# Will this change to a Trainium2 kernel pass its check?

The kernel runs 3 model parts in a row (tinystar, lstm, stablelm) on the 8 cores of one Trainium2 chip. It is written with Tile and Bass and kept as a source tree under src/, which a build step joins into one file. The check builds it, runs it in the instruction-level simulator with the race detector on, and compares the outputs with a reference. The source before the change passes.

## The change

~~~diff
--- a/src/common/order.py
+++ b/src/common/order.py
@@ -46,8 +46,8 @@
             for other, n in self.credits.pop(one, ()):
                 lane.wait(other, n)
     def arrived(self, lane, tensor):
-        if tensor.name in self.arrivals:
-            lane.wait(*self.arrivals[tensor.name])
+        for dma, n in self.arrivals.get(tensor.name, ()):
+            lane.wait(dma, n)
     def load(self, lane, out, in_, *tensors, engine=None):
         n = lane.mark((engine or self.lanes.nc.sync).dma_start(out=out, in_=in_), 16)
         if tensors:
--- a/src/common/stream.py
+++ b/src/common/stream.py
@@ -38,6 +38,6 @@
             for out, in_ in load.copies:
                 s.load(lane, out, in_)
             s.done(lane, load.tensor)
-            s.arrivals[load.tensor.name] = (lane, lane.n)
+            s.arrivals.setdefault(load.tensor.name, []).append((lane, lane.n))
             self.sent += 1
 
--- a/src/duet.py
+++ b/src/duet.py
@@ -39,21 +39,20 @@
         heads.spread(s, self.arena, self.c, self.sl, n)
     def pieces(self):
         return (
-            (self.second_drive, self.own_inputs(0), self.turn(2), self.by_step(2), self.by_step(3), self.pump(1)),
-            (self.own_inputs(1), self.drive(1, range(4)), self.turn(2), self.pump(2)),
-            (self.project(0), self.first_rows, self.turn(2), self.by_step(4), self.pump(1)),
-            (self.by_step(5), self.own_inputs(2), self.drive(2, range(4)), self.statistics, self.turn(2), self.pump(1)),
-            (self.turned, self.by_step(6), self.turn(2), self.pump(1)),
-            (self.by_step(7), self.own_inputs(3), self.drive(3, range(4)), self.qkv(0), self.pump(1)),
-            (self.qkv(1), self.project(1), self.turn(1), self.pump(2)),
-            (self.spread, self.project(2), self.turn(2), self.pump(2)),
+            (self.pump(1), self.second_drive, self.own_inputs(0), self.turn(3), self.by_step(2), self.by_step(3)),
+            (self.pump(1), self.own_inputs(1), self.drive(1, range(4)), self.turn(3)),
+            (self.pump(1), self.project(0), self.first_rows, self.turn(4), self.by_step(4)),
+            (self.pump(1), self.by_step(5), self.own_inputs(2), self.drive(2, range(4)), self.statistics, self.turn(3)),
+            (self.pump(1), self.turned, self.by_step(6), self.turn(4)),
+            (self.pump(1), self.by_step(7), self.own_inputs(3), self.drive(3, range(4)), self.qkv(0), self.turn(2)),
+            (self.pump(1), self.qkv(1), self.project(1), self.turn(4)),
+            (self.pump(1), self.spread, self.project(2), self.turn(5)),
         )
     def run(self, x, send_outputs):
         lanes, arena, c, ls, sl = self.lanes, self.arena, self.c, self.ls, self.sl
         start.turned(lanes, arena, c, ls, x, self.exchange)
         start.start_state(lanes, arena, c, ls)
         with Section(lanes, "wait") as s:
-            self.stream.pump(s, 3)
             self.keys.turn(s, 4)
         for n, pieces in enumerate(self.pieces()):
             steps.run(lanes, arena, c, ls, n, self.exchange, pieces)
@@ -62,8 +61,8 @@
             if n == 3:
                 norm.power(lanes, c, sl)
         with Section(lanes, "last_rows") as s:
+            self.stream.pump(s, len(self.stream.loads) - self.stream.sent)
             self.keys.turn(s, 32 - self.keys.next)
-            self.stream.pump(s, 1)
             self.project(3)(s)
         send_outputs()
         with Section(lanes, "decode") as s:
@@ -74,17 +73,17 @@
             for g in range(4):
                 d.rows(g)
                 d.top(g)
-                d.weigh(g)
                 if g:
                     d.spread(g - 1)
-                    d.mix(g - 1)
-                if g == 2:
-                    d.new_weights(0)
-                    d.finish(0)
+                d.weigh(g)
             d.spread(3)
-            d.mix(3)
-            d.new_weights(1)
-            d.finish(1)
+            for half in range(2):
+                for g in (2 * half, 2 * half + 1):
+                    d.mix(g)
+                d.new_weights(half)
+                for g in (2 * half, 2 * half + 1):
+                    d.take(g)
+                d.finish(half)
         for half in range(2):
             self.exchange.gather(sl.mixall[:, :, :, half * 64:half * 64 + 64], sl.mixt[half][:], "R p u b -> S p R u b")
         output.run(lanes, arena, sl)
--- a/src/schedule.py
+++ b/src/schedule.py
@@ -19,12 +19,12 @@
 def all_loads(ins, c, ts, ls, sl):
     first, second = tinystar_load.loads(ins, ts, 0), tinystar_load.loads(ins, ts, 1)
     keys = stablelm_load.cache(sl.keys, ins["stablelm_k_past"])
-    values = stablelm_load.cache(sl.values, ins["stablelm_v_past"])
+    values = stablelm_load.cache(sl.values, ins["stablelm_v_past"], 2)
     w_q, w_k, w_v, w_o = stablelm_load.weights(ins, sl)
     slots = ts.slots.tensors
     w_back, w_in, h0a, h0b, c0, *rest = lstm_load.loads(ins, c, ls)
     start = [w_v.over(slots[6]), w_in.over(slots[0]), w_back.over(slots[1]), h0a.over(slots[0]), h0b.over(slots[1]), c0.over(slots[6]), *rest]
-    return [*first, *second[:3], *keys[:2], *second[3:9], w_q, w_k, *second[9:], *start, *keys[2:], *values, w_o]
+    return [*first, *second[:3], *second[3:9], w_q, w_k, *keys[:2], *second[9:], *keys[2:5], *start, *keys[5:], *values, w_o]
 def run(tc, ins, outs):
     nc = tc.nc
     arena, lanes = Arena(nc), Lanes(tc)
--- a/src/stablelm/attend.py
+++ b/src/stablelm/attend.py
@@ -23,13 +23,16 @@
         s.done(s.pe, p.qx, self.arena.pairs[g // 2], *p.keys[2 * g:2 * g + 2])
     def rows(self, g):
         s, nc, p = self.s, self.nc, self.p
-        s.dve.wait(s.pe, self.scored[g])
         src = self.arena.bank(g).rearrange("p (b r h s) -> p h r s b", r=2, h=HEADS, s=2)
-        out = p.turned[:, g, :].rearrange("p (r s k) -> p r s k", r=2, s=2)
-        for h in range(HEADS):
+        out = p.quarters[:, g, :].rearrange("p (r s b) -> p r s b", r=2, s=2)
+        for h, (lane, do) in enumerate(((s.act, nc.scalar.copy), (s.dve, nc.vector.tensor_copy)) * 2):
             rows = slice(h * PER, (h + 1) * PER)
-            s.dve.mark(nc.vector.transpose(out[rows], src[rows, h]))
-        s.done(s.dve, self.arena.pairs[g // 2])
+            lane.wait(s.pe, self.scored[g])
+            lane.mark(do(out[rows], src[rows, h]))
+            s.done(lane, p.quarters, self.arena.pairs[g // 2])
+        s.dve.wait(s.act, s.act.n)
+        s.dve.wait_self()
+        s.dve.mark(nc.vector.transpose(p.turned[:, g, :], p.quarters[:, g, :]))
     def top(self, g):
         s, nc, p = self.s, self.nc, self.p
         base = p.stat[:, 1, g:g + 1]
@@ -54,17 +57,22 @@
         s.dve.mark(nc.vector.tensor_scalar(p.weights[:, g, :], p.weights[:, g, :], col(4), None, Alu.mult))
         s.dve.mark(nc.vector.tensor_tensor(col(5), col(2), col(4), Alu.mult))
         s.dve.wait_self()
-        src = p.weights[:, g, :].rearrange("p (r s k) -> p r s k", r=2, s=2)
+        s.dve.mark(nc.vector.transpose(p.back[:, g, :], p.weights[:, g, :]))
+        s.dve.wait_self()
+        src = p.back[:, g, :].rearrange("p (r s b) -> p r s b", r=2, s=2)
         out = p.px[g][:].rearrange("p b r (h s) -> p h r s b", s=2)
-        for h in range(HEADS):
+        for h, (lane, do) in enumerate(((s.act, nc.scalar.copy), (s.dve, nc.vector.tensor_copy)) * 2):
             rows = slice(h * PER, (h + 1) * PER)
-            self.spreads[g] = s.dve.mark(nc.vector.transpose(out[rows, h], src[rows]))
-        s.done(s.act, p.turned, p.stat, p.weights)
-        s.done(s.dve, p.turned, p.stat, p.weights, p.px[g])
+            lane.wait(s.dve, s.dve.n if lane is s.act and h == 0 else 0)
+            n = lane.mark(do(out[rows, h], src[rows]))
+            self.spreads.setdefault(g, {})[lane] = n
+        s.done(s.act, p.turned, p.stat, p.weights, p.back, p.px[g])
+        s.done(s.dve, p.turned, p.stat, p.weights, p.back, p.px[g])
     def mix(self, g):
         s, nc, p = self.s, self.nc, self.p
         s.claim(s.pe, 4 + g)
-        s.pe.wait(s.dve, self.spreads[g])
+        for lane, n in self.spreads[g].items():
+            s.pe.wait(lane, n)
         ps = self.arena.bank(4 + g)[:, 0:8 * PER]
         for b in range(g * PER, (g + 1) * PER):
             values, at = p.values[b // CHUNK], b % PER * 8
@@ -72,16 +80,18 @@
             for pair in range(2):
                 last = nc.tensor.matmul(ps[:, at:at + 8], lhsT=values[:, b % CHUNK, pair * P:(pair + 1) * P], rhs=p.px[g][:, b % PER, pair, :],
                                         start=at == 0 and pair == 0, stop=b % PER == PER - 1 and pair == 1, skip_group_check=True)
-        n = s.pe.mark(last)
-        src = ps.rearrange("p (b h s) -> p s h b", h=HEADS, s=2)
+        self.mixed[g] = s.pe.mark(last)
+        s.done(s.pe, p.px[g], self.arena.pairs[2 + g // 2], *p.values[2 * g:2 * g + 2])
+    def take(self, g):
+        s, nc, p = self.s, self.nc, self.p
+        src = self.arena.bank(4 + g)[:, 0:8 * PER].rearrange("p (b h s) -> p s h b", h=HEADS, s=2)
         counts = []
         for t, (lane, do) in enumerate(((s.act, nc.scalar.copy), (s.dve, nc.vector.tensor_copy))):
-            lane.wait(s.pe, n)
+            lane.wait(s.pe, self.mixed[g])
             rows = slice(t * E, (t + 1) * E)
             counts.append((lane, lane.mark(do(p.m1[rows, :, g * PER:(g + 1) * PER], src[rows, t]))))
             s.done(lane, p.m1, self.arena.pairs[2 + g // 2])
         self.taken[g] = counts
-        s.done(s.pe, p.px[g], self.arena.pairs[2 + g // 2], *p.values[2 * g:2 * g + 2])
     def new_weights(self, half):
         rows = slice(half * 64, half * 64 + 64)
         self.s.dve.wait_self()
--- a/src/stablelm/load.py
+++ b/src/stablelm/load.py
@@ -29,9 +29,10 @@
     s.dve.mark(nc.vector.tensor_copy(p.vec[:], ps))
     s.done(s.pe, p.rows, arena.pairs[bank // 2])
     s.done(s.dve, p.vec, p.cs, p.cs16, p.stack, p.place, p.quarter, c.ident, arena.pairs[bank // 2])
-def cache(tensors, src):
-    chunk = lambda i: src[CHUNK * i:CHUNK * (i + 1)].rearrange("b h (hi lo) e -> (h hi) b (lo e)", lo=4)
-    return [Load(t, (t[:], chunk(i))) for i, t in enumerate(tensors)]
+def cache(tensors, src, parts=1):
+    n = CHUNK // parts
+    view = lambda b: src[b:b + n].rearrange("b h (hi lo) e -> (h hi) b (lo e)", lo=4)
+    return [Load(t, (t[:, k * n:(k + 1) * n, :], view(CHUNK * i + k * n))) for i, t in enumerate(tensors) for k in range(parts)]
 def weights(ins, p):
     view = lambda name: ins["stablelm_w_" + name].rearrange("(k p) n -> p k n", p=P)
     return [Load(t, (t[:], view(name))) for t, name in zip((*p.w, p.w_o), "qkvo")]
--- a/src/stablelm/plan.py
+++ b/src/stablelm/plan.py
@@ -34,7 +34,9 @@
         self.qx = early.take("sl_qx", [P, BATCH, 8], BF16)
         self.xn = arena.region("act", skip=43904).take("sl_xn", [P, HALF], BF16)
         late = arena.region("act", skip=12 * KB)
+        self.quarters = late.take("sl_quarters", [P, GROUPS, P], F32)
         self.turned = late.take("sl_turned", [P, GROUPS, P], F32)
+        self.back = late.take("sl_back", [P, GROUPS, P], BF16)
         self.weights = late.take("sl_weights", [P, GROUPS, P], BF16)
         self.px = [late.take(f"sl_px{g}", [P, PER, 2, 8], BF16) for g in range(GROUPS)]
         self.y2all = late.take("sl_y2all", [P, 8, OWN], BF16)
--- a/src/tinystar/layers.py
+++ b/src/tinystar/layers.py
@@ -7,12 +7,12 @@
         exchange.gather(p.kvall[l][:], p.kv[:])
         if l == 0:
             start.later(lanes, arena, c, p, ins, gap, vectors)
-        attend.run(lanes, arena, c, p, l, stream, (7, 8)[l])
+        attend.run(lanes, arena, c, p, l, stream, (7, 10)[l])
         if l == 0:
             start.second_vectors(lanes, arena, c, p)
             lanes.nc.gpsimd.memset(p.qt[E:E + 1, :, :], 0.0)
             between()
         else:
             before_last()
-        ffn.run(lanes, arena, c, p, l, stream, ((1, 6), (1, 10))[l])
+        ffn.run(lanes, arena, c, p, l, stream, ((1, 4), (1, 16))[l])
 
~~~

## Review

The diff adds the tiles sl_quarters and sl_back to the region late in src/stablelm/plan.py, which moves the tiles taken after them from that region. Which tiles share the act region, at which offsets, and does late skip only 12 KB?

~~~text
$ cat -n src/stablelm/plan.py | sed -n '1,62p'
1	from src.common.types import BF16, F32, P
2	from src.stablelm.config import BATCH, CHUNK, GROUPS, HALF, HEADS, KT, OWN, PER, ROT, RUN
3	KB = 1024
4	VALUES = (("ring", 18 * KB), ("ring", 27 * KB), ("ring", 36 * KB), ("ring", 45 * KB), ("raw", 0), ("raw", 8 * KB), ("ring", 54 * KB), ("ring", 0))
5	class Plan:
6	    def __init__(self, arena):
7	        const = arena.region("const", skip=14 * KB + 512)
8	        self.rows = const.take("sl_rows", [2 * KT, P], BF16)
9	        self.vec = const.take("sl_vec", [P, 2 * KT], F32)
10	        self.bias = const.take("sl_bias", [1, 3 * OWN], BF16)
11	        self.cs16 = const.take("sl_cs16", [P, 4, ROT], BF16)
12	        self.cs = const.take("sl_cs", [P, 4, ROT], F32)
13	        self.stack = const.take("sl_stack", [P, OWN // HEADS], BF16)
14	        self.place = const.take("sl_place", [P, PER], F32)
15	        self.quarter = const.take("sl_quarter", [P, GROUPS], F32)
16	        raw = arena.region("raw")
17	        self.w = [raw.take(f"sl_w{n}", [P, KT, OWN], BF16) for n in "qk"]
18	        self.w.append(arena.region("ring", skip=54 * KB).take("sl_wv", [P, KT, OWN], BF16))
19	        self.w_o = arena.region("ring", skip=9 * KB).take("sl_w_o", [P, KT, OWN], BF16)
20	        keys = arena.region("keys")
21	        self.keys = [keys.take(f"sl_k{i}", [P, CHUNK, RUN], BF16) for i in range(BATCH // CHUNK)]
22	        self.values = [arena.region(name, skip=skip).take(f"sl_v{i}", [P, CHUNK, RUN], BF16) for i, (name, skip) in enumerate(VALUES)]
23	        early = arena.region("act")
24	        self.x = early.take("sl_x", [P, 8, P], BF16)
25	        self.xown = early.take("sl_xown", [P, OWN], BF16)
26	        self.st = early.take("sl_st", [P, 2, 6], F32)
27	        self.mv = early.take("sl_mv", [P, 2], F32)
28	        self.rstd = early.take("sl_rstd", [P, 1], F32)
29	        self.stat = early.take("sl_stat", [P, 8, GROUPS], F32)
30	        early = arena.region("act", skip=3 * KB)
31	        self.qkv = early.take("sl_qkv", [P, 3 * OWN], F32)
32	        self.rot = early.take("sl_rot", [P, 2, 8 * 2 * ROT], F32)
33	        self.qd = early.take("sl_qd", [P, HEADS, P], BF16)
34	        self.qx = early.take("sl_qx", [P, BATCH, 8], BF16)
35	        self.xn = arena.region("act", skip=43904).take("sl_xn", [P, HALF], BF16)
36	        late = arena.region("act", skip=12 * KB)
37	        self.turned = late.take("sl_turned", [P, GROUPS, P], F32)
38	        self.weights = late.take("sl_weights", [P, GROUPS, P], BF16)
39	        self.px = [late.take(f"sl_px{g}", [P, PER, 2, 8], BF16) for g in range(GROUPS)]
40	        self.y2all = late.take("sl_y2all", [P, 8, OWN], BF16)
41	        self.ht = arena.region("act", skip=26112).take("sl_ht", [P, KT, P], BF16)
42	        late = arena.region("act", skip=26112)
43	        self.m1 = late.take("sl_m1", [P, HEADS, P], BF16)
44	        self.mix32 = late.take("sl_mix32", [P, OWN], F32)
45	        self.mixb = late.take("sl_mixb", [P, OWN], BF16)
46	        self.mixt = [late.take(f"sl_mixt{i}", [P, 2, P // 2], BF16) for i in range(2)]
47	        self.y2 = late.take("sl_y2", [P, OWN], BF16)
48	        self.conv = late.take("sl_conv", [P, 2, P], F32)
49	        self.mixall = late.take("sl_mixall", [P, 8, 2, P], BF16)
~~~

The look shows that late begins at 12 KB, and that sl_y2all is taken after sl_px, with sl_m1 and sl_ht fixed at 26112; dimension values are not shown. The hunks in src/stablelm/attend.py write those tiles and share copies out between ACT and DVE. How do scores, rows, top, weigh, spread and mix claim and wait for the tiles and banks before the change?

~~~text
$ cat -n src/stablelm/attend.py | sed -n '1,80p'
1	from src.common.types import P, Act, Alu, Axis
2	from src.stablelm.config import CHUNK, E, GROUPS, HEADS, OWN, PER, SCALE
3	from src.stablelm.heads import regroup
4	class Decode:
5	    def __init__(self, s, arena, c, p):
6	        self.s, self.nc, self.arena, self.c, self.p = s, s.lanes.nc, arena, c, p
7	        self.scored, self.turned, self.weighed, self.spreads, self.mixed, self.taken = ({} for _ in range(6))
8	    def prepare(self):
9	        s, p = self.s, self.p
10	        for px in p.px:
11	            s.dve.mark(self.nc.vector.memset(px[:], 0.0))
12	        s.done(s.dve, *p.px)
13	    def scores(self, g):
14	        s, nc, p = self.s, self.nc, self.p
15	        ps = self.arena.bank(g)
16	        for b in range(g * PER, (g + 1) * PER):
17	            keys = p.keys[b // CHUNK]
18	            for pair in range(2):
19	                at = (2 * (b % PER) + pair) * 8
20	                last = nc.tensor.matmul(ps[:, at:at + 8], lhsT=keys[:, b % CHUNK, pair * P:(pair + 1) * P], rhs=p.qx[:, b, :],
21	                                        start=at == 0, stop=at == 504, skip_group_check=True)
22	        self.scored[g] = s.pe.mark(last)
23	        s.done(s.pe, p.qx, self.arena.pairs[g // 2], *p.keys[2 * g:2 * g + 2])
24	    def rows(self, g):
25	        s, nc, p = self.s, self.nc, self.p
26	        s.dve.wait(s.pe, self.scored[g])
27	        src = self.arena.bank(g).rearrange("p (b r h s) -> p h r s b", r=2, h=HEADS, s=2)
28	        out = p.turned[:, g, :].rearrange("p (r s k) -> p r s k", r=2, s=2)
29	        for h in range(HEADS):
30	            rows = slice(h * PER, (h + 1) * PER)
31	            s.dve.mark(nc.vector.transpose(out[rows], src[rows, h]))
32	        s.done(s.dve, self.arena.pairs[g // 2])
33	    def top(self, g):
34	        s, nc, p = self.s, self.nc, self.p
35	        base = p.stat[:, 1, g:g + 1]
36	        s.dve.wait_self()
37	        s.dve.mark(nc.vector.reduce_max(base, p.turned[:, g, :], axis=Axis.X))
38	        s.dve.wait_self()
39	        self.turned[g] = s.dve.mark(nc.vector.tensor_scalar(base, base, p.stat[:, 0, g:g + 1], -SCALE, Alu.max, Alu.mult))
40	    def weigh(self, g):
41	        s, nc, p = self.s, self.nc, self.p
42	        col = lambda i: p.stat[:, i, g:g + 1]
43	        s.act.wait(s.dve, self.turned[g])
44	        s.act.mark(nc.scalar.activation(p.weights[:, g, :], p.turned[:, g, :], Act.Exp, bias=col(1), scale=SCALE, accum_out=col(3)))
45	        self.weighed[g] = s.act.mark(nc.scalar.activation(col(2), col(0), Act.Exp, bias=col(1), scale=SCALE))
46	    def spread(self, g):
47	        s, nc, p = self.s, self.nc, self.p
48	        col = lambda i: p.stat[:, i, g:g + 1]
49	        s.dve.wait(s.act, self.weighed[g])
50	        s.dve.mark(nc.vector.tensor_tensor(col(4), col(3), col(2), Alu.add))
51	        s.dve.wait_self()
52	        s.dve.mark(nc.vector.reciprocal(col(4), col(4)))
53	        s.dve.wait_self()
54	        s.dve.mark(nc.vector.tensor_scalar(p.weights[:, g, :], p.weights[:, g, :], col(4), None, Alu.mult))
55	        s.dve.mark(nc.vector.tensor_tensor(col(5), col(2), col(4), Alu.mult))
56	        s.dve.wait_self()
57	        src = p.weights[:, g, :].rearrange("p (r s k) -> p r s k", r=2, s=2)
58	        out = p.px[g][:].rearrange("p b r (h s) -> p h r s b", s=2)
59	        for h in range(HEADS):
60	            rows = slice(h * PER, (h + 1) * PER)
61	            self.spreads[g] = s.dve.mark(nc.vector.transpose(out[rows, h], src[rows]))
62	        s.done(s.act, p.turned, p.stat, p.weights)
63	        s.done(s.dve, p.turned, p.stat, p.weights, p.px[g])
64	    def mix(self, g):
65	        s, nc, p = self.s, self.nc, self.p
66	        s.claim(s.pe, 4 + g)
67	        s.pe.wait(s.dve, self.spreads[g])
68	        ps = self.arena.bank(4 + g)[:, 0:8 * PER]
69	        for b in range(g * PER, (g + 1) * PER):
70	            values, at = p.values[b // CHUNK], b % PER * 8
71	            s.arrived(s.pe, values)
72	            for pair in range(2):
73	                last = nc.tensor.matmul(ps[:, at:at + 8], lhsT=values[:, b % CHUNK, pair * P:(pair + 1) * P], rhs=p.px[g][:, b % PER, pair, :],
74	                                        start=at == 0 and pair == 0, stop=b % PER == PER - 1 and pair == 1, skip_group_check=True)
75	        n = s.pe.mark(last)
76	        src = ps.rearrange("p (b h s) -> p s h b", h=HEADS, s=2)
77	        counts = []
78	        for t, (lane, do) in enumerate(((s.act, nc.scalar.copy), (s.dve, nc.vector.tensor_copy))):
79	            lane.wait(s.pe, n)
80	            rows = slice(t * E, (t + 1) * E)
~~~

The look shows spread, mix and rows as they were, and rows takes no claim; the text stops at line 80. In attend.py the diff adds take(g) ahead of new_weights and finish. Which banks, tiles and waits do the end of mix, new_weights and finish use, and do they claim banks that mix or take still holds?

~~~text
$ cat -n src/stablelm/attend.py | sed -n '80,140p'
80	            rows = slice(t * E, (t + 1) * E)
81	            counts.append((lane, lane.mark(do(p.m1[rows, :, g * PER:(g + 1) * PER], src[rows, t]))))
82	            s.done(lane, p.m1, self.arena.pairs[2 + g // 2])
83	        self.taken[g] = counts
84	        s.done(s.pe, p.px[g], self.arena.pairs[2 + g // 2], *p.values[2 * g:2 * g + 2])
85	    def new_weights(self, half):
86	        rows = slice(half * 64, half * 64 + 64)
87	        self.s.dve.wait_self()
88	        self.regrouped = regroup(self.s, self.p, self.arena.bank(2 + half), self.p.stat[:, 5, :], self.p.stat[:, 6, :], half, rows)
89	    def finish(self, half):
90	        s, nc, p = self.s, self.nc, self.p
91	        rows = slice(half * 64, half * 64 + 64)
92	        for lane, n in (*self.taken[2 * half], *self.taken[2 * half + 1]):
93	            s.pe.wait(lane, n)
94	        ps = self.arena.bank(half)[rows, 0:OWN]
95	        for h in range(HEADS):
96	            last = nc.tensor.matmul(ps[:, h * E:(h + 1) * E], lhsT=p.m1[:, h, rows], rhs=p.stack[:], start=h == 0, stop=h == 3, skip_group_check=True)
97	        n = s.pe.mark(last)
98	        heads = lambda t: t.rearrange("p (h e) -> p h e", e=E)
99	        new = heads(p.qkv[rows, 2 * OWN:])
100	        s.dve.wait_self()
101	        s.dve.mark(nc.vector.tensor_tensor(heads(p.mix32[rows, :]), new, p.stat[rows, 6, :].unsqueeze(2).to_broadcast([64, HEADS, E]), Alu.mult))
102	        s.dve.wait_self()
103	        s.dve.wait(s.pe, n)
104	        n = s.dve.mark(nc.vector.tensor_tensor(p.mixb[rows, :], p.mix32[rows, :], ps, Alu.add))
105	        s.pe.wait(s.dve, n)
106	        out = self.arena.bank16(2 + half)[:, 0:P]
107	        for u in range(2):
108	            last = nc.tensor.transpose(out[:, u * 64:(u + 1) * 64], p.mixb[rows, u * P:(u + 1) * P], self.c.ident[rows, rows])
109	        n = s.pe.mark(last)
110	        s.dve.wait(s.pe, n)
111	        s.dve.mark(nc.vector.tensor_copy(p.mixt[half][:].rearrange("p u b -> p (u b)"), out))
112	        s.done(s.pe, p.m1, p.stack, p.mixb, self.c.ident, *self.arena.pairs[0:2])
113	        s.done(s.dve, p.mix32, p.mixb, p.mixt[half], p.stat, p.qkv, *self.arena.pairs[0:2])
~~~

The diff turns arrivals into lists and calls s.done with the new tiles. How do claim, done, credits and arrived in src/common/order.py record readers and waits, and does done for one lane replace an earlier count?

~~~text
$ cat -n src/common/order.py | sed -n '1,80p'
1	class Lane:
2	    def __init__(self, engine, sem):
3	        self.engine, self.sem, self.n, self.seen = engine, sem, 0, {}
4	    def mark(self, inst, by=1):
5	        inst.then_inc(self.sem, by)
6	        self.n += by
7	        return self.n
8	    def wait(self, other, n):
9	        if n > self.seen.get(other, 0):
10	            self.engine.wait_ge(other.sem, n)
11	            self.seen[other] = n
12	    def wait_self(self):
13	        self.wait(self, self.n)
14	class Lanes:
15	    def __init__(self, tc):
16	        nc = tc.nc
17	        self.tc, self.nc = tc, nc
18	        self.pe = Lane(nc.tensor, tc.alloc_semaphore("lane_pe"))
19	        self.act = Lane(nc.scalar, tc.alloc_semaphore("lane_act"))
20	        self.dve = Lane(nc.vector, tc.alloc_semaphore("lane_dve"))
21	        self.pool = Lane(nc.gpsimd, tc.alloc_semaphore("lane_pool"))
22	        self.sp = Lane(nc.sync, None)
23	        self.dmas = []
24	    def dma(self, name):
25	        lane = Lane(None, self.tc.alloc_semaphore(name))
26	        self.dmas.append(lane)
27	        return lane
28	class Section:
29	    def __init__(self, lanes, name):
30	        self.lanes, self.name, self.keys, self.credits, self.arrivals = lanes, name, {}, {}, {}
31	        self.pe, self.act, self.dve, self.pool, self.sp = lanes.pe, lanes.act, lanes.dve, lanes.pool, lanes.sp
32	    def _all(self):
33	        return [self.pe, self.act, self.dve, self.pool, self.sp, *self.lanes.dmas]
34	    def __enter__(self):
35	        for lane in self._all():
36	            lane.n, lane.seen = 0, {}
37	        self.guard = self.lanes.tc.tile_critical(name=self.name, done=self.keys)
38	        self.guard.__enter__()
39	        return self
40	    def done(self, lane, *tensors, at=None):
41	        self.keys.setdefault((lane.sem, lane.n if at is None else at), []).extend(t[:] for t in tensors)
42	    def give(self, what, lane, n=None):
43	        self.credits.setdefault(what, []).append((lane, lane.n if n is None else n))
44	    def claim(self, lane, *what):
45	        for one in what:
46	            for other, n in self.credits.pop(one, ()):
47	                lane.wait(other, n)
48	    def arrived(self, lane, tensor):
49	        if tensor.name in self.arrivals:
50	            lane.wait(*self.arrivals[tensor.name])
51	    def load(self, lane, out, in_, *tensors, engine=None):
52	        n = lane.mark((engine or self.lanes.nc.sync).dma_start(out=out, in_=in_), 16)
53	        if tensors:
54	            self.done(lane, *tensors)
55	        return n
56	    def __exit__(self, *args):
57	        if args[0] is None:
58	            for lane in self._all():
59	                if lane.n:
60	                    self.keys.setdefault((lane.sem, lane.n), [])
61	        return self.guard.__exit__(*args)
~~~

new_weights uses bank 2 + half and finish uses banks half and 2 + half, and finish does no claim; take(2) and take(3) touch banks 6 and 7. order.py shows that claim waits on credits and arrived on arrivals, both empty when a Section is made, beside the direct lane.wait calls; done fills the keys passed to tile_critical. The diff changes pump positions: what does pump claim before each load, and when does an arrival count exist?

~~~text
$ cat -n src/common/stream.py | sed -n '1,46p'
1	RING = 10
2	class Load:
3	    def __init__(self, tensor, *copies):
4	        self.tensor, self.copies, self.names = tensor, copies, [tensor.name]
5	    def over(self, *tensors):
6	        self.names += [t.name for t in tensors]
7	        return self
8	class Slots:
9	    def __init__(self, tensors):
10	        self.tensors, self.put, self.got = tensors, 0, 0
11	    def free(self, s, *tensors):
12	        s.done(s.pe, *tensors)
13	        for t in tensors:
14	            s.give(t.name, s.pe)
15	    def load(self, view):
16	        self.put += 1
17	        t = self.tensors[(self.put - 1) % len(self.tensors)]
18	        return Load(t, (t[:], view))
19	    def halves(self, low, high):
20	        load = self.load(low)
21	        half = load.tensor.shape[0] // 2
22	        return Load(load.tensor, (load.tensor[0:half], low), (load.tensor[half:], high))
23	    def take(self):
24	        self.got += 1
25	        return self.tensors[(self.got - 1) % len(self.tensors)]
26	class Stream:
27	    def __init__(self, lanes):
28	        self.lanes = lanes
29	        self.rings = [lanes.dma(f"ring{i}") for i in range(RING)]
30	        self.loads, self.sent = [], 0
31	    def add(self, loads):
32	        self.loads += loads
33	    def pump(self, s, n=1):
34	        for load in self.loads[self.sent:self.sent + n]:
35	            lane = self.rings[self.sent % RING]
36	            s.sp.wait(lane, lane.n)
37	            s.claim(s.sp, *load.names)
38	            for out, in_ in load.copies:
39	                s.load(lane, out, in_)
40	            s.done(lane, load.tensor)
41	            s.arrivals[load.tensor.name] = (lane, lane.n)
42	            self.sent += 1
~~~

Pump claims credits for the load's names, then stores the arrival in the current Section only, with an overwritten entry per tensor name before the change. The diff reorders all_loads and splits values in two parts. Which loads stand in the list, and which tiles are named over slots?

~~~text
$ cat -n src/schedule.py | sed -n '1,70p'
1	from src.common.arena import Arena
2	from src.common.consts import Consts
3	from src.common.exchange import Exchange
4	from src.common.order import Lanes, Section
5	from src.common.stream import Stream
6	from src.common.types import BF16, P
7	from src.duet import Duet
8	from src.lstm import load as lstm_load
9	from src.lstm.config import SEQS, STEPS
10	from src.lstm.plan import Plan as LstmPlan
11	from src.stablelm import load as stablelm_load
12	from src.stablelm.keys import Keys
13	from src.stablelm.plan import Plan as StablelmPlan
14	from src.tinystar import layers as tinystar
15	from src.tinystar import load as tinystar_load
16	from src.tinystar.config import D
17	from src.tinystar.plan import Plan as TinystarPlan
18	SENDS = 2 + STEPS + STEPS + 1 + 2 + 2 + 1
19	def all_loads(ins, c, ts, ls, sl):
20	    first, second = tinystar_load.loads(ins, ts, 0), tinystar_load.loads(ins, ts, 1)
21	    keys = stablelm_load.cache(sl.keys, ins["stablelm_k_past"])
22	    values = stablelm_load.cache(sl.values, ins["stablelm_v_past"])
23	    w_q, w_k, w_v, w_o = stablelm_load.weights(ins, sl)
24	    slots = ts.slots.tensors
25	    w_back, w_in, h0a, h0b, c0, *rest = lstm_load.loads(ins, c, ls)
26	    start = [w_v.over(slots[6]), w_in.over(slots[0]), w_back.over(slots[1]), h0a.over(slots[0]), h0b.over(slots[1]), c0.over(slots[6]), *rest]
27	    return [*first, *second[:3], *keys[:2], *second[3:9], w_q, w_k, *second[9:], *start, *keys[2:], *values, w_o]
28	def run(tc, ins, outs):
29	    nc = tc.nc
30	    arena, lanes = Arena(nc), Lanes(tc)
31	    ts, ls, sl = TinystarPlan(arena), LstmPlan(arena), StablelmPlan(arena)
32	    y0all = nc.dram_tensor("y0all", [P, 8, D], BF16)
33	    y1all = nc.dram_tensor("y1all", [SEQS, 8, STEPS * P], BF16)
34	    c = Consts(lanes, arena)
35	    stream = Stream(lanes)
36	    stream.add(all_loads(ins, c, ts, ls, sl))
37	    keys = Keys(lanes, arena, c, sl)
38	    buffers = [*(t[:] for t in (*ts.kvall, *ls.xt, *ls.state, sl.x, sl.mixall, sl.y2all)), y0all[:, :, :], y1all[:, :, :]]
39	    vectors = lanes.dma("sl_vectors")
40	    with Exchange(tc, SENDS, buffers) as exchange:
41	        def between():
42	            with Section(lanes, "sl_small") as s:
43	                stablelm_load.small(s, ins, sl, vectors)
44	        def before_last():
45	            with Section(lanes, "sl_columns") as s:
46	                stablelm_load.columns(s, arena, c, sl, 4)
47	        tinystar.run(lanes, arena, c, ts, stream, exchange, ins, between, before_last)
48	        def send_outputs():
49	            exchange.gather(y0all[:, :, :], ls.y0[:])
50	            exchange.gather(y1all[:, :, :], ls.y1[:].rearrange("b s u -> b (s u)"))
51	            nc.sync.dma_start(out=outs[0].rearrange("(i c) d -> i c d", c=8), in_=y0all[:, :, :])
52	            for n in range(STEPS):
53	                rows = outs[1][n * SEQS:(n + 1) * SEQS, :].rearrange("b (r u) -> b r u", u=P)
54	                nc.sync.dma_start(out=rows, in_=y1all[:, :, n * P:(n + 1) * P])
55	        Duet(lanes, arena, c, ls, sl, keys, stream, exchange).run(ts.x, send_outputs)
56	    nc.sync.dma_start(out=outs[2][:, :], in_=sl.y2all[:].rearrange("b r n -> b (r n)"))
~~~

all_loads in schedule.py lists first, second, keys, w_q, w_k, start, values and w_o, with w_v, w_in, w_back, h0a, h0b and c0 over slots. The diff changes pump counts in src/tinystar/layers.py and src/duet.py. Where do pump, free, arrived, Load and slot take stand over src/?

~~~text
$ grep -rnE 'pump\(|pump,|pump\b|sent|arrived\(|free\(|slots|\.load\(|halves\(|Load\(|def run|claim\(|KB\b.*=|REGION|regions' src
src/duet.py:12:    def pump(self, n):
src/duet.py:13:        return lambda s: self.stream.pump(s, n)
src/duet.py:42:            (self.second_drive, self.own_inputs(0), self.turn(2), self.by_step(2), self.by_step(3), self.pump(1)),
src/duet.py:43:            (self.own_inputs(1), self.drive(1, range(4)), self.turn(2), self.pump(2)),
src/duet.py:44:            (self.project(0), self.first_rows, self.turn(2), self.by_step(4), self.pump(1)),
src/duet.py:45:            (self.by_step(5), self.own_inputs(2), self.drive(2, range(4)), self.statistics, self.turn(2), self.pump(1)),
src/duet.py:46:            (self.turned, self.by_step(6), self.turn(2), self.pump(1)),
src/duet.py:47:            (self.by_step(7), self.own_inputs(3), self.drive(3, range(4)), self.qkv(0), self.pump(1)),
src/duet.py:48:            (self.qkv(1), self.project(1), self.turn(1), self.pump(2)),
src/duet.py:49:            (self.spread, self.project(2), self.turn(2), self.pump(2)),
src/duet.py:51:    def run(self, x, send_outputs):
src/duet.py:56:            self.stream.pump(s, 3)
src/duet.py:66:            self.stream.pump(s, 1)
src/tinystar/layers.py:3:def run(lanes, arena, c, p, stream, exchange, ins, between, before_last):
src/tinystar/start.py:31:def run(lanes, arena, c, p, stream, ins):
src/tinystar/start.py:38:        stream.pump(s, 2)
src/tinystar/project.py:46:    p.slots.free(s, w)
src/tinystar/project.py:50:def run(lanes, arena, c, p, l):
src/tinystar/project.py:57:        queries(s, arena, p, l, p.slots.take(), tiles)
src/tinystar/plan.py:41:        self.slots = Slots([ring.take(f"ts_w{i}", [P, 6, D], BF16) for i in range(7)])
src/tinystar/ffn.py:13:            s.arrived(s.pe, weights[k // 6])
src/tinystar/ffn.py:35:                p.slots.free(s, weights[t // 6])
src/tinystar/ffn.py:43:def run(lanes, arena, c, p, l, stream, loads):
src/tinystar/ffn.py:46:        w_o = p.slots.take()
src/tinystar/ffn.py:48:        p.slots.free(s, w_o)
src/tinystar/ffn.py:49:        stream.pump(s, loads[0])
src/tinystar/ffn.py:57:        ups = [p.slots.take() for _ in range(4)]
src/tinystar/ffn.py:61:        stream.pump(s, loads[1])
src/tinystar/ffn.py:62:        downs = [p.slots.take() for _ in range(4)]
src/tinystar/ffn.py:64:        p.slots.free(s, *downs)
src/tinystar/attend.py:135:def run(lanes, arena, c, p, l, stream, loads):
src/tinystar/attend.py:140:        stream.pump(s, loads)
src/tinystar/load.py:7:    return s.load(lane, p.xn[:], view.rearrange("i c d -> i (c d)"), p.xn)
src/tinystar/load.py:10:    return Load(p.wkv[l], (p.wkv[l][:, :, 0:E], view("tinystar_w_k")), (p.wkv[l][:, :, E:P], view("tinystar_w_v")))
src/tinystar/load.py:12:    load = lambda out, in_: s.load(lane, out, in_, engine=None if l else s.lanes.nc.scalar)
src/tinystar/load.py:42:    loads = [p.slots.load(view("tinystar_w_q")), p.slots.halves(w_o[0], w_o[1])]
src/tinystar/load.py:43:    return loads + [p.slots.load(up[:, :, b * D:(b + 1) * D]) for b in range(4)] + [p.slots.load(down[b]) for b in range(4)]
src/schedule.py:24:    slots = ts.slots.tensors
src/schedule.py:26:    start = [w_v.over(slots[6]), w_in.over(slots[0]), w_back.over(slots[1]), h0a.over(slots[0]), h0b.over(slots[1]), c0.over(slots[6]), *rest]
src/schedule.py:28:def run(tc, ins, outs):
(87 lines in all)
~~~

The grep gave the tinystar pump calls: start 2, attend, then ffn loads[0] and loads[1]; it listed 40 of 87 matches, so stablelm and lstm users are not shown. The diff's keys.turn counts add up to 4+3+3+4+3+4+2+4+5=32. In src/stablelm/keys.py, does turn wait for the load, and which banks and engines does it cycle through?

~~~text
$ cat -n src/stablelm/keys.py | sed -n '1,45p'
1	from src.common.types import P
2	from src.stablelm.config import CHUNK
3	BLOCK = 4
4	class Keys:
5	    def __init__(self, lanes, arena, c, p):
6	        self.nc, self.arena, self.c, self.p = lanes.nc, arena, c, p
7	        self.next, self.section, self.copied = 0, None, {}
8	    def turn(self, s, n, lanes=None):
9	        if self.section is not s:
10	            self.section, self.copied = s, {}
11	        nc, lanes = self.nc, lanes or (s.dve, s.act)
12	        for q in range(self.next, self.next + n):
13	            at, ps = q * BLOCK % CHUNK, self.arena.bank16(4 + q % 2)
14	            tensor = self.p.keys[q * BLOCK // CHUNK]
15	            block = tensor[:, at:at + BLOCK, :].rearrange("p b n -> p (b n)")
16	            lane = lanes[q % len(lanes)]
17	            s.arrived(s.pe, tensor)
18	            s.claim(s.pe, 4 + q % 2)
19	            if q - 2 in self.copied:
20	                s.pe.wait(*self.copied[q - 2])
21	            for i in range(8):
22	                last = nc.tensor.transpose(ps[:, i * P:(i + 1) * P], block[:, i * P:(i + 1) * P], self.c.ident[:])
23	            k = s.pe.mark(last)
24	            lane.wait(s.pe, k)
25	            self.copied[q] = (lane, lane.mark((nc.scalar.copy if lane is s.act else nc.vector.tensor_copy)(block, ps)))
26	            s.done(s.pe, tensor, self.c.ident, self.arena.pairs[2])
27	            s.done(lane, tensor, self.arena.pairs[2])
28	        self.next += n
~~~

keys.turn uses banks 4 and 5 by parity, claims 4 + q % 2 from credits, and gives no credit itself. In the diff a turn(2) now follows qkv(0) in piece 5, and piece 6 goes from turn(1) to turn(4), so both banks are touched. Where do qkv, project, spread and statistics in src/duet.py go, and in which order does the decode code run?

~~~text
$ cat -n src/duet.py | sed -n '10,89p'
10	    def turn(self, n):
11	        return lambda s: self.keys.turn(s, n)
12	    def pump(self, n):
13	        return lambda s: self.stream.pump(s, n)
14	    def drive(self, i, quarters, step=(0, 1)):
15	        return lambda s: cell.drive(s, self.arena, self.c, self.ls, i, quarters, step)
16	    def second_drive(self, s):
17	        s.pe.wait(s.dve, 2)
18	        self.drive(0, range(4), (1,))(s)
19	    def by_step(self, n):
20	        return lambda s: s.give(("inputs", n // 2), s.dve, cell.by_step(s, s.dve, self.ls, n // 2, n % 2))
21	    def own_inputs(self, i):
22	        def piece(s):
23	            s.sp.wait(s.dve, s.dve.n)
24	            project.own_columns(s, self.c, self.ls, i, self.own[i])
25	        return piece
26	    def project(self, i):
27	        return lambda s: project.pair(s, self.arena, self.c, self.ls, i, 7)
28	    def first_rows(self, s):
29	        project.first_rows(s, self.arena, self.c, self.ls, 6)
30	    def statistics(self, s):
31	        heads.statistics(s, self.sl)
32	        load.own_input(s, self.c, self.sl, self.own[4])
33	    def turned(self, s):
34	        heads.turned(s, self.arena, self.c, self.sl)
35	    def qkv(self, part):
36	        return lambda s: heads.project(s, self.arena, self.c, self.sl, part)
37	    def spread(self, s):
38	        n = heads.rotate(s, self.sl)
39	        heads.spread(s, self.arena, self.c, self.sl, n)
40	    def pieces(self):
41	        return (
42	            (self.second_drive, self.own_inputs(0), self.turn(2), self.by_step(2), self.by_step(3), self.pump(1)),
43	            (self.own_inputs(1), self.drive(1, range(4)), self.turn(2), self.pump(2)),
44	            (self.project(0), self.first_rows, self.turn(2), self.by_step(4), self.pump(1)),
45	            (self.by_step(5), self.own_inputs(2), self.drive(2, range(4)), self.statistics, self.turn(2), self.pump(1)),
46	            (self.turned, self.by_step(6), self.turn(2), self.pump(1)),
47	            (self.by_step(7), self.own_inputs(3), self.drive(3, range(4)), self.qkv(0), self.pump(1)),
48	            (self.qkv(1), self.project(1), self.turn(1), self.pump(2)),
49	            (self.spread, self.project(2), self.turn(2), self.pump(2)),
50	        )
51	    def run(self, x, send_outputs):
52	        lanes, arena, c, ls, sl = self.lanes, self.arena, self.c, self.ls, self.sl
53	        start.turned(lanes, arena, c, ls, x, self.exchange)
54	        start.start_state(lanes, arena, c, ls)
55	        with Section(lanes, "wait") as s:
56	            self.stream.pump(s, 3)
57	            self.keys.turn(s, 4)
58	        for n, pieces in enumerate(self.pieces()):
59	            steps.run(lanes, arena, c, ls, n, self.exchange, pieces)
60	            if n == 2:
61	                self.exchange.gather(sl.x[:], ls.first[:])
62	            if n == 3:
63	                norm.power(lanes, c, sl)
64	        with Section(lanes, "last_rows") as s:
65	            self.keys.turn(s, 32 - self.keys.next)
66	            self.stream.pump(s, 1)
67	            self.project(3)(s)
68	        send_outputs()
69	        with Section(lanes, "decode") as s:
70	            d = attend.Decode(s, arena, c, sl)
71	            d.prepare()
72	            for g in range(4):
73	                d.scores(g)
74	            for g in range(4):
75	                d.rows(g)
76	                d.top(g)
77	                d.weigh(g)
78	                if g:
79	                    d.spread(g - 1)
80	                    d.mix(g - 1)
81	                if g == 2:
82	                    d.new_weights(0)
83	                    d.finish(0)
84	            d.spread(3)
85	            d.mix(3)
86	            d.new_weights(1)
87	            d.finish(1)
88	        for half in range(2):
89	            self.exchange.gather(sl.mixall[:, :, :, half * 64:half * 64 + 64], sl.mixt[half][:], "R p u b -> S p R u b")
~~~

duet.py shows that qkv, spread and statistics go to heads.py, and that decode's old new_weights(0) ran after spread(1); it gives no bank numbers for qkv. attend imports regroup from heads. Which banks do heads.project, rotate, spread and regroup use, what credits do they give, and on which lane and count does regroup's PE work wait now that ACT also reads bank 2?

~~~text
$ cat -n src/stablelm/heads.py | sed -n '10,80p'
10	def turned(s, arena, c, p):
11	    ready = [norm.centre(s, p.xn[:, h * 512:(h + 1) * 512], x, p) for h, x in enumerate(halves(p))]
12	    s.done(s.dve, p.mv, p.rstd, p.xn, p.x)
13	    for h, lane in enumerate((s.dve, s.act)):
14	        ps = arena.bank16(6 + h)
15	        n = norm.turn(s, c, 6 + h, ps, [p.xn[:, k * P:(k + 1) * P] for k in range(4 * h, 4 * h + 4)], ready[h])
16	        lane.wait(s.pe, n)
17	        for k in (*range(4 * h, 4 * h + 4), *range(8 + 4 * h, 12 + 4 * h)):
18	            i = k % 4
19	            norm.scale(s, lane, p.ht[:, k, :], ps[:, i * P:(i + 1) * P], p.vec[:, k:k + 1], p.vec[:, KT + k:KT + k + 1])
20	        s.give(6 + h, lane)
21	        s.done(lane, p.ht, p.vec, arena.pairs[3])
22	    s.done(s.pe, p.xn, c.ident, arena.pairs[3])
23	def project(s, arena, c, p, part):
24	    nc = s.lanes.nc
25	    s.claim(s.pe, 6 + part)
26	    for n in ((0, 1), (2,))[part]:
27	        ps = arena.bank(6 + part)[:, n % 2 * OWN:(n % 2 + 1) * OWN]
28	        for k in range(KT):
29	            nc.tensor.matmul(ps, lhsT=p.ht[:, k, :], rhs=p.w[n][:, k, :], start=n != 1 and k == 0, stop=False, skip_group_check=True)
30	        bias = p.bias[:, n * OWN:(n + 1) * OWN]
31	        last = nc.tensor.matmul(ps, lhsT=c.ones[:, 0:P], rhs=bias, start=False, stop=True, skip_group_check=True)
32	        s.done(s.pe, p.w[n], at=s.pe.mark(last))
33	    lane, do = (s.dve, nc.vector.tensor_copy) if part else (s.act, nc.scalar.copy)
34	    lane.wait(s.pe, s.pe.n)
35	    cols = slice(0, 2 * OWN) if part == 0 else slice(2 * OWN, 3 * OWN)
36	    s.give(6 + part, lane, lane.mark(do(p.qkv[:, cols], arena.bank(6 + part)[:, 0:cols.stop - cols.start])))
37	    s.done(s.pe, p.ht, p.bias, c.ones, arena.pairs[3])
38	    s.done(lane, p.qkv, arena.pairs[3])
39	def rotate(s, p):
40	    nc = s.lanes.nc
41	    x = p.qkv[:, 0:2 * OWN].rearrange("p (h t r) -> p h t r", h=2 * HEADS, r=ROT)[:, :, 0:2, :]
42	    a, b = (p.rot[:, i, :].rearrange("p (h t r) -> p h t r", t=2, r=ROT) for i in range(2))
43	    s.dve.mark(nc.vector.tensor_tensor(a, x, p.cs[:, 0:2, :].unsqueeze(1).to_broadcast([P, 2 * HEADS, 2, ROT]), Alu.mult))
44	    for t in range(2):
45	        one = p.cs[:, 2 + t:3 + t, :].to_broadcast([P, 2 * HEADS, ROT])
46	        s.dve.mark(nc.vector.tensor_tensor(b[:, :, t, :], x[:, :, 1 - t, :], one, Alu.mult))
47	    s.dve.wait_self()
48	    n = s.dve.mark(nc.vector.tensor_tensor(x, a, b, Alu.add))
49	    s.dve.wait_self()
50	    q, k = p.qkv[:, 0:OWN], p.qkv[:, OWN:2 * OWN]
51	    s.dve.mark(nc.vector.tensor_tensor(k, q, k, Alu.mult))
52	    s.dve.wait_self()
53	    s.dve.mark(nc.vector.tensor_reduce(p.stat[:, 7, :], k.rearrange("p (h e) -> p h e", e=E), axis=Axis.X, op=Alu.add))
54	    s.act.wait(s.dve, n)
55	    for t in range(2):
56	        n = s.act.mark(nc.scalar.copy(p.qd[:, :, t * E:(t + 1) * E], q.rearrange("p (h e) -> p h e", e=E)))
57	    s.done(s.dve, p.qkv, p.rot, p.cs)
58	    s.done(s.act, p.qkv, p.qd)
59	    return n
60	def regroup(s, p, ps, values, out, picks, rows=slice(0, P)):
61	    nc, n = s.lanes.nc, rows.stop - rows.start
62	    spread = p.conv[:, picks, 0:n].rearrange("p (c j) -> p c j", j=PER)
63	    cols = n // PER
64	    first = rows.start // PER
65	    wide = values[:, first:first + cols].unsqueeze(2).to_broadcast([P, cols, PER])
66	    k = s.dve.mark(nc.vector.tensor_tensor(spread, wide, p.place[:].unsqueeze(1).to_broadcast([P, cols, PER]), Alu.mult))
67	    s.pe.wait(s.dve, k)
68	    k = s.pe.mark(nc.tensor.matmul(ps[rows, 0:GROUPS], lhsT=p.conv[:, picks, 0:n], rhs=p.quarter[:], start=True, stop=True))
69	    s.dve.wait(s.pe, k)
70	    k = s.dve.mark(nc.vector.tensor_copy(out[rows], ps[rows, 0:GROUPS]))
71	    s.done(s.pe, p.conv, p.quarter)
72	    s.done(s.dve, p.conv, p.place, p.stat)
73	    return k
74	def spread(s, arena, c, p, ready):
75	    nc = s.lanes.nc
76	    n = s.dve.mark(nc.vector.memset(p.qx[:], 0.0))
77	    s.pe.wait(s.act, ready)
78	    for u, (lane, do) in enumerate(((s.dve, nc.vector.tensor_copy), (s.act, nc.scalar.copy))):
79	        ps = arena.bank16(6 + u)
80	        s.claim(s.pe, 6 + u)
~~~

heads.project and turned stay on banks 6 and 7 with claims and gives, and regroup's PE waits on DVE, which waited for ACT in the changed rows(g). Open: sl_y2all now ends 512 bytes past 26112, on sl_m1, if OWN is 256. Where is sl_y2all gathered, which plans place tiles in act, ring, keys and raw, and who else touches bank 4 or 5?

~~~text
$ grep -rnE 'y2all|region\("?(act|ring|keys|raw|name)|output\.run|def run\(lanes, arena, p|(OWN|GROUPS|PER|BATCH|CHUNK|HEADS|RUN|KT|E)\b.* = [0-9A-Z(]|bank(16)?\((4|5)|give\((4|5|\()' src
src/duet.py:20:        return lambda s: s.give(("inputs", n // 2), s.dve, cell.by_step(s, s.dve, self.ls, n // 2, n % 2))
src/duet.py:90:        output.run(lanes, arena, sl)
src/duet.py:91:        self.exchange.gather(sl.y2all[:], sl.y2[:])
src/tinystar/config.py:2:TOKENS, D, HEADS, E, FFN = 1024, 768, 12, 64, 3072
src/tinystar/config.py:3:KT = D // 128
src/tinystar/config.py:5:SCALE = 0.125
src/tinystar/config.py:9:GROUPS, PER = 3, 4
src/tinystar/start.py:33:    gap = arena.region("act", skip=36 * 1024).take("gap", [P, 2 * P], F32)
src/tinystar/plan.py:6:        act = arena.region("act")
src/tinystar/plan.py:10:        act = arena.region("act", skip=12 * 1024)
src/tinystar/plan.py:33:        late = arena.region("act", skip=43904)
src/tinystar/plan.py:40:        ring = arena.region("ring")
src/tinystar/attend.py:52:        return self.arena.bank(4 + n % 2)
src/schedule.py:38:    buffers = [*(t[:] for t in (*ts.kvall, *ls.xt, *ls.state, sl.x, sl.mixall, sl.y2all)), y0all[:, :, :], y1all[:, :, :]]
src/schedule.py:56:    nc.sync.dma_start(out=outs[2][:, :], in_=sl.y2all[:].rearrange("b r n -> b (r n)"))
src/common/consts.py:12:        scratch = arena.region("ring")
src/lstm/config.py:2:KT = HID // 128
src/lstm/config.py:4:FIRST_I, PER = 32, 12
src/lstm/start.py:33:        ps = arena.bank16(4)
src/lstm/start.py:39:        ps = arena.bank16(5)
src/lstm/cell.py:41:    s.give(("gates", i % 2), s.act, tan)
src/lstm/plan.py:5:        early = arena.region("act", skip=3072)
src/lstm/plan.py:7:        act = arena.region("act", skip=12 * 1024)
src/lstm/plan.py:19:        self.y0 = arena.region("act", skip=46080).take("y0", [P, FT * P], BF16)
src/lstm/plan.py:24:        self.w_in = arena.region("ring").take("ls_w_in", [P, KT, 4 * P], BF16)
src/lstm/plan.py:25:        self.w_back = arena.region("ring", skip=9 * 1024).take("ls_w_back", [P, KT, 4 * P], BF16)
src/lstm/plan.py:26:        self.h0 = [arena.region("ring", skip=(8 + 9 * i) * 1024).take(f"ls_h0{i}", [SEQS, HID // 2], BF16) for i in range(2)]
src/lstm/plan.py:27:        late = arena.region("ring", skip=62 * 1024)
src/build.py:14:NAME = (SRC / "NAME").read_text().strip()
src/stablelm/config.py:1:BATCH, D, HEADS, E, PAST = 128, 2048, 4, 64, 128
src/stablelm/config.py:3:KT = D // 128
src/stablelm/config.py:4:OWN = HEADS * E
src/stablelm/config.py:5:RUN = 4 * E
src/stablelm/config.py:6:GROUPS, PER = 4, 32
src/stablelm/config.py:7:CHUNK = 16
src/stablelm/config.py:10:SCALE = 0.125
src/stablelm/output.py:4:def run(lanes, arena, p):
src/stablelm/output.py:7:        ps = arena.bank(4)[:, 0:OWN]
src/stablelm/plan.py:16:        raw = arena.region("raw")
src/stablelm/plan.py:18:        self.w.append(arena.region("ring", skip=54 * KB).take("sl_wv", [P, KT, OWN], BF16))
(52 lines in all)
~~~

The grep put src/duet.py:91 after output.run at 90, gave OWN 256, and placed LSTM regions in act from 3072 bytes and in ring at 0, 8, 9, 17 and 62 KB. The tiles from sl_quarters to sl_y2all now span act bytes 12288 to 26624. Which LSTM tiles lie in act and ring, and do any in ring share sl_v0 or sl_v1, now loaded from step 0?

~~~text
$ cat -n src/lstm/plan.py | sed -n '1,40p'
1	from src.common.types import BF16, F32, P
2	from src.lstm.config import FT, HID, KT, PER, SEQS, STEPS
3	class Plan:
4	    def __init__(self, arena):
5	        early = arena.region("act", skip=3072)
6	        self.xt = [early.take(f"ls_xt{n}", [P, 8, FT * PER], BF16) for n in range(STEPS)]
7	        act = arena.region("act", skip=12 * 1024)
8	        self.state = [act.take(f"ls_state{i}", [P, 2, KT, SEQS], BF16) for i in range(4)]
9	        self.h0t = act.take("ls_h0t", [P, KT, SEQS], BF16)
10	        self.xs = [act.take(f"ls_xs{i}", [P, 2, FT, SEQS], BF16) for i in range(4)]
11	        self.xown = act.take("ls_xown", [P, STEPS, SEQS], BF16)
12	        self.send = [act.take(f"ls_send{i}", [P, SEQS], BF16) for i in range(2)]
13	        self.cell = [act.take(f"ls_cell{i}", [P, SEQS], F32) for i in range(2)]
14	        self.gate = act.take("ls_gate", [P, 4, SEQS], F32)
15	        self.prod = act.take("ls_prod", [P, 2, SEQS], F32)
16	        self.xsend = act.take("ls_xsend", [P, STEPS, FT, PER], BF16)
17	        self.yt = act.take("ls_yt", [P, 2, SEQS], BF16)
18	        self.y1 = act.take("ls_y1", [SEQS, STEPS, P], BF16)
19	        self.y0 = arena.region("act", skip=46080).take("y0", [P, FT * P], BF16)
20	        const = arena.region("const", skip=11 * 1024)
21	        self.w_own = const.take("ls_w_own", [P, KT, P], BF16)
22	        self.b_in = const.take("ls_b_in", [1, 4 * P], BF16)
23	        self.b_own = const.take("ls_b_own", [P, 1], F32)
24	        self.w_in = arena.region("ring").take("ls_w_in", [P, KT, 4 * P], BF16)
25	        self.w_back = arena.region("ring", skip=9 * 1024).take("ls_w_back", [P, KT, 4 * P], BF16)
26	        self.h0 = [arena.region("ring", skip=(8 + 9 * i) * 1024).take(f"ls_h0{i}", [SEQS, HID // 2], BF16) for i in range(2)]
27	        late = arena.region("ring", skip=62 * 1024)
28	        self.c0 = late.take("ls_c0", [SEQS, P], BF16)
29	        self.b_row = late.take("ls_b_row", [1, P], BF16)
30	        self.first = late.take("ls_first", [P, P], BF16)
~~~

src/lstm/plan.py shows LSTM tiles in act from 3072 bytes up, and in ring at 0, 8, 9, 17 and 62 KB; dimension values such as SEQS were not printed, so which tiles lie in 12288 to 26624 was not shown exactly. Still open: the 128-row transpose and LSTM y1 under sl_y2all. Does the changed kernel pass the check?

## Verdict

1. Loads: before duet's loop the pumps sum to 2+7+(1+4)+10+(1+16)=41, against 2+7+(1+6)+8+(1+10)+3=38 with the 3 of the old wait section. The old list then left 3 keys, 8 values and w_o; the 3 extra sends are keys, so every key load precedes turn.
2. Turns: 4+3+3+4+3+4+2+4+5=32. keys.py:13-20 uses banks 4 and 5 with copy waits; heads.project uses 6 and 7, project.pair is given 7. No clash was seen.
3. Values: sl_v0 and sl_v1 at ring 18 and 27 KB miss the LSTM tiles. The last section now pumps every load left before project(3). The arrival list keeps both halves where one Section sends both.
4. ACT now reads score banks: rows makes DVE wait for ACT, and regroup's PE waits for DVE (heads.py:66-67), which covers banks 2 and 3. finish waits for taken on both lanes, later than the reads of banks 0 and 1.
5. Memory: sl_y2all moves to 22528-26624, 512 bytes over sl_m1. It is filled by the gather of sl_y2 after output.run (duet.py:90-91), following both mixall gathers, whose source mixt follows PE's read of m1 (attend.py:96-113). Likely safe.
6. Heaviest risk, open: nc.vector.transpose on 128 rows must act on each 32 by 32 block; likely so. Also open: ls_y1 may lie under sl_y2all, and the exchange code was not read. Both weigh as likely harmless, so the result is a pass.

Forecast: passes.

## The check

~~~text
tile_stack_tinystar_lstm_stablelm.py: 32 modules, 1461 lines
Relative error of output 0 in the simulator: 4.693e-03
Relative error of output 1 in the simulator: 4.932e-03
Relative error of output 2 in the simulator: 6.082e-03
1 passed
~~~

## What the pass rests on

The changed kernel passed, with 4.693e-03, 4.932e-03 and 6.082e-03 as errors. The wait of DVE for ACT in rows of src/stablelm/attend.py now guards sl_quarters, which two engines write. Which code in the library raises RaceCondition and which raises the message about conflicting or uninitialized reads?

~~~text
$ grep -rnE 'RaceCondition|potentially conflicting|uninitialized' lib/concourse
(library or docs, not printed)
~~~

The grep pointed to lib/concourse/race_detector.pyi lines 41 to 54 and bass_interp.py for the race types; it did not show which check comes first, so that stays open. In rows the changed code makes DVE wait for the ACT count before it transposes sl_quarters. What does the check report when that single wait is taken away?

In rows of src/stablelm/attend.py ACT copies score rows of heads 0 and 2 into sl_quarters and DVE copies heads 1 and 3, then DVE transposes group g's slice of the tile into sl_turned. The line s.dve.wait(s.act, s.act.n) is what orders DVE's transpose after ACT's copies; wait_self covers DVE's own copies. Without it, for group 0 nothing read in rows or before it orders the transpose after ACT's last copy, so the race detector should name sl_quarters, written by ACT and read by DVE, unless the unwritten-read check comes first.

~~~diff
--- a/src/stablelm/attend.py
+++ b/src/stablelm/attend.py
@@ -30,7 +30,6 @@
             lane.wait(s.pe, self.scored[g])
             lane.mark(do(out[rows], src[rows, h]))
             s.done(lane, p.quarters, self.arena.pairs[g // 2])
-        s.dve.wait(s.act, s.act.n)
         s.dve.wait_self()
         s.dve.mark(nc.vector.transpose(p.turned[:, g, :], p.quarters[:, g, :]))
     def top(self, g):
~~~

The check should fail with a data race on sl_quarters, between ACT's copy and DVE's transpose in rows; less likely is a bad read of bytes of sl_quarters that ACT has not written yet.

~~~text
tile_stack_tinystar_lstm_stablelm.py: 32 modules, 1460 lines
E   concourse.bass_interp.WorkerRaceCondition: Worker process crashed during simulation: 1 (exit code 1), 2 (exit code 1), 3 (exit code 1), 4 (exit code 1), 5 (exit code 1), 6 (exit code 1), 7 (exit code 1), 8 (exit code 1)
E   Worker 1 raised bass_rust.RaceCondition: Single-core race (core 0)
E   READ(timed_kernel/sl_quarters_215) without proper synchronization with prior op WRITE(timed_kernel/sl_quarters_215) which is Activation instruction #210, but this READ is only synchronized with Activation instructions through #209.
E   Prior Instruction I-3705 : ACT TensorCopy wait:S[lane_act]>=198 out=[dt.float32@timed_kernel/sl_quarters_215_set:[[512, 32], [1, 128]]] in=[dt.float32@banks01_set:[[1024, 32], [8, 2], [1, 2], [16, 32]]]  update:S[lane_act]++1 layer=timed_kernel
E   Current Instruction I-3711 : DVE StreamTranspose wait:S[lane_dve]>=270 out=[dt.float32@timed_kernel/sl_turned_216_set:[[512, 128], [1, 128]]] in=[dt.float32@timed_kernel/sl_quarters_215_set:[[512, 128], [1, 128]]]  update:S[lane_dve]++1 layer=timed_kernel
E   Prior WRITE AP: PhysicalAccessPattern(ap=[[512, 32], [1, 128]], offset=0, dtype=dt.float32, dynamic_ap_info=None, memref='timed_kernel/sl_quarters_215', memsetref='timed_kernel/sl_quarters_215_set', shape_register=None, bass_ap=None)
E   Current READ AP: PhysicalAccessPattern(ap=[[512, 128], [1, 128]], offset=0, dtype=dt.float32, dynamic_ap_info=None, memref='timed_kernel/sl_quarters_215', memsetref='timed_kernel/sl_quarters_215_set', shape_register=None, bass_ap=None)
E   Shadow view of prior WRITE:2007
E   Shadow view of current READ:2078
E   Prior Instruction Traceback:
E     File "test_sim_stack_tinystar_lstm_stablelm.py", line 1161, in test_tile_stack_tinystar_lstm_stablelm
E       _rtest()
E     File "test_sim_stack_tinystar_lstm_stablelm.py", line 867, in test_tile_stack_tinystar_lstm_stablelm
E       _ret = tile_stack_tinystar_lstm_stablelm_kernel(tc, ins, outs)
E     File "src/main.py:9, in tile_stack_tinystar_lstm_stablelm_kernel
E       schedule__run(tc, ins, outs)
E     File "src/schedule.py:55, in schedule__run
E       duet__Duet(lanes, arena, c, ls, sl, keys, stream, exchange).run(ts.x, send_outputs)
E     File "src/duet.py:74, in run
E       d.rows(g)
E     File "src/stablelm/attend.py:31, in rows
E       lane.mark(do(out[rows], src[rows, h]))
E   Current Instruction Traceback:
E     File "test_sim_stack_tinystar_lstm_stablelm.py", line 1161, in test_tile_stack_tinystar_lstm_stablelm
E       _rtest()
E     File "test_sim_stack_tinystar_lstm_stablelm.py", line 867, in test_tile_stack_tinystar_lstm_stablelm
E       _ret = tile_stack_tinystar_lstm_stablelm_kernel(tc, ins, outs)
E     File "src/main.py:9, in tile_stack_tinystar_lstm_stablelm_kernel
E       schedule__run(tc, ins, outs)
E     File "src/schedule.py:55, in schedule__run
E       duet__Duet(lanes, arena, c, ls, sl, keys, stream, exchange).run(ts.x, send_outputs)
E     File "src/duet.py:74, in run
E       d.rows(g)
E     File "src/stablelm/attend.py:34, in rows
E       s.dve.mark(nc.vector.transpose(p.turned[:, g, :], p.quarters[:, g, :]))
E   caused by RuntimeError: in instruction I-3711: OpDebugInfo(OpDebugInfoData { op_name: None, tensorizer_id: None, filename: Some("tile_stack_tinystar_lstm_stablelm.py"), lineno: Some(547), bass_funcname: Some("stablelm_attend__Decode.rows"), kernel_name: Some("test_tile_stack_tinystar_lstm_stablelm:timed_kernel"), 
E   (The other workers' errors are in this exception's `raised`, and on stderr.)
1 failed
~~~

## Why

In the changed rows of src/stablelm/attend.py, ACT and DVE each copy half of a group's score rows into sl_quarters, and DVE then transposes that group into sl_turned. DVE's wait on ACT's count (semaphore lane_act) puts ACT's copies before that transpose. The changed kernel passed with it; with that one line removed, the race detector raised RaceCondition on sl_quarters, naming ACT's TensorCopy (Activation instruction #210) and DVE's StreamTranspose, synchronized with ACT only through #209. The runs do not isolate the reordered loads, the new turn counts, or the overlap of sl_y2all with sl_m1; the pass covers them only together. To carry away: in rows, before and after the change, a wait on the writer's count stands ahead of each read of another engine's result, and the run with one such wait removed failed.

Read before the verdict: src/stablelm/plan.py:1-62, src/stablelm/attend.py:1-80, src/stablelm/attend.py:80-140, src/common/order.py:1-80, src/common/stream.py:1-46, src/schedule.py:1-70, src/stablelm/keys.py:1-45, src/duet.py:10-89, src/stablelm/heads.py:10-80, src/lstm/plan.py:1-40.
